# Will this change to a Trainium2 kernel pass its check?

The kernel runs 3 model parts in a row (tinystar, lstm, stablelm) on the 8 cores of one Trainium2 chip. It is written with Tile and Bass and kept as a source tree under src/, which a build step joins into one file. The check builds it, runs it in the instruction-level simulator with the race detector on, and compares the outputs with a reference. The source before the change passes.

## The change

~~~diff
--- a/src/duet.py
+++ b/src/duet.py
@@ -46,11 +46,10 @@
         project.first_rows(s, self.arena, self.c, self.ls, 6)
     def statistics(self, s):
         heads.statistics(s, self.sl)
+    def own_columns(self, s):
         load.own_input(s, self.c, self.sl, self.own)
     def turned(self, s):
         heads.turned(s, self.arena, self.c, self.sl)
-    def scaled(self, s):
-        heads.scaled(s, s.act, self.arena, self.sl, 1)
     def qkv(self, part):
         return lambda s: heads.project(s, self.arena, self.c, self.sl, part)
     def rotate(self, s):
@@ -70,13 +69,13 @@
     def pieces(self):
         low, high = (0, 1), (2, 3)
         return (
-            (self.second_drive, self.by_step(2), self.by_step(3), self.own_inputs(0), self.turn(2), self.late(3), self.drive(1, low), self.warm(2),
-             self.turn(2)),
+            (self.second_drive, self.by_step(2), self.by_step(3), self.own_inputs(0), self.turn(2), self.late(3), self.drive(1, low), self.turn(2)),
             (self.drive(1, high), self.by_step(4), self.by_step(5), self.own_inputs(1), self.columns, self.late(3), self.drive(2, low)),
-            (self.product(0), self.first_rows, self.turn(3), self.late(3), self.turned_rows(0), self.drive(2, high), self.turn(1), self.warm(2)),
-            (self.statistics, self.by_step(6), self.by_step(7), self.late(3), self.own_inputs(2), self.drive(3, low)),
-            (self.drive(3, high), self.scaled, self.turn(4), self.late(3), self.own_inputs(3), self.qkv(0)),
-            (self.turn(4), self.late(4), self.qkv(1), self.rotate, self.qkv(2)),
+            (self.product(0), self.drive(2, (2,)), self.first_rows, self.turn(3), self.late(3), self.drive(2, (3,)), self.turned_rows(0),
+             self.turn(3)),
+            (self.statistics, self.by_step(6), self.by_step(7), self.late(3), self.own_inputs(2), self.drive(3, (0, 1, 2))),
+            (self.drive(3, (3,)), self.turn(4), self.late(3), self.own_inputs(3), self.own_columns, self.qkv(0), self.turn(2)),
+            (self.turn(4), self.late(4), self.qkv(1), self.rotate),
             (self.product(1), self.queries, self.decode.prepare, self.late(4), self.turn(4), self.scores(0), self.turned_rows(1),
              self.scores(1), self.rows(0)),
             (self.late(5), self.product(2), self.rows(1), self.exp, self.turn(4), self.scores(2), self.weigh(0), self.weigh(1),
@@ -107,7 +106,6 @@
                 norm.power(lanes, c, sl, self.exchange.cc.last_trigger)
                 with Section(lanes, "centre") as s:
                     self.turned(s)
-                    self.turn(4)(s)
         self.mix()
         for half in range(2):
             self.exchange.gather(sl.mixall[half][:].rearrange("p r u b -> p r (u b)"), sl.mixt[half][:].rearrange("p u b -> p (u b)"))
@@ -134,10 +132,11 @@
             d.mix(s, 1)
             d.take(s, 0)
             d.take(s, 1)
+            self.qkv(2)(s)
+            self.turned_rows(3)(s)
             d.finish(s, 0)
-            self.turned_rows(3)(s)
+            d.spread(s, 3)
             d.mix(s, 2)
-            d.spread(s, 3)
             d.mix(s, 3)
             d.new_weights(s, 1)
             d.take(s, 2)
--- a/src/stablelm/attend.py
+++ b/src/stablelm/attend.py
@@ -127,6 +127,7 @@
         n = s.pe.mark(last)
         heads = lambda t: t.rearrange("p (h e) -> p h e", e=E)
         new = heads(p.qkv[rows, 2 * OWN:])
+        s.claim(s.dve, "qkv")
         s.dve.wait_self()
         s.dve.mark(nc.vector.tensor_tensor(heads(p.mix32[rows, :]), new, p.stat[rows, 6, :].unsqueeze(2).to_broadcast([64, HEADS, E]), Alu.mult))
         s.dve.wait_self()
--- a/src/stablelm/heads.py
+++ b/src/stablelm/heads.py
@@ -12,9 +12,9 @@
     s.done(s.dve, p.mv, p.rstd, p.xn, p.x)
     for h in range(2):
         n = norm.turn(s, c, 6 + h, arena.bank16(6 + h), [p.xn[:, k * P:(k + 1) * P] for k in range(4 * h, 4 * h + 4)], ready[h])
-        if h == 0:
-            s.dve.wait(s.pe, n)
-            scaled(s, s.dve, arena, p, 0)
+        lane = (s.dve, s.act)[h]
+        lane.wait(s.pe, n)
+        scaled(s, lane, arena, p, h)
     s.done(s.pe, p.xn, c.ident, arena.pairs[3])
 def scaled(s, lane, arena, p, h):
     ps = arena.bank16(6 + h)
@@ -22,22 +22,19 @@
         i = k % 4
         norm.scale(s, lane, p.ht[:, k, :], ps[:, i * P:(i + 1) * P], p.vec[:, k:k + 1], p.vec[:, KT + k:KT + k + 1])
     s.give(6 + h, lane)
-    s.give("ht", lane)
     s.done(lane, p.ht, p.vec, arena.pairs[3])
 def project(s, arena, c, p, n):
     nc = s.lanes.nc
     bank, cols = 6 + n % 2, slice(n * OWN, (n + 1) * OWN)
     s.claim(s.pe, bank)
     ps = arena.bank(bank)[:, 0:OWN]
-    order = (*range(4), *range(8, 12), *range(4, 8), *range(12, 16))
-    for k in order:
-        if k == 4:
-            s.claim(s.pe, "ht")
+    for k in range(KT):
         nc.tensor.matmul(ps, lhsT=p.ht[:, k, :], rhs=p.w[n][:, k, :], start=k == 0, stop=False)
     k = s.pe.mark(nc.tensor.matmul(ps, lhsT=c.ones[:, 0:P], rhs=p.bias[:, cols], start=False, stop=True))
     s.give(p.w[n].name, s.pe, k)
     lane = s.dve if n % 2 else s.act
     s.give(bank, lane, moves.copy_after(s, lane, p.qkv[:, cols], ps, (s.pe, k)))
+    s.give("qkv", lane)
     s.hand(s.pe, p.ht)
     s.done(s.pe, p.w[n], p.bias, c.ones, arena.pairs[3])
     s.done(lane, p.qkv, arena.pairs[3])
--- a/src/stablelm/plan.py
+++ b/src/stablelm/plan.py
@@ -44,7 +44,7 @@
         self.conv = dead.take("sl_conv", [P, 2, P], F32)
         assert dead.at <= arena.region("const", skip=11 * KB).at
         self.ht = arena.region("act", skip=26112).take("sl_ht", [P, KT, P], BF16)
-        late = arena.region("act", skip=26112)
+        late = arena.region("act", skip=16 * KB)
         self.m1 = late.take("sl_m1", [P, HEADS, P], BF16)
         self.mix32 = late.take("sl_mix32", [P, OWN], F32)
         self.mixb = late.take("sl_mixb", [P, OWN], BF16)
~~~

## Review

The change moves the late region in plan.py, drops the "ht" claim, adds a "qkv" claim and reorders pieces in duet.py. This call reads src/stablelm/plan.py: what lies at the act region from 16 KB on, and which tiles does late place there?

~~~text
$ cat -n src/stablelm/plan.py | sed -n '1,80p'
1	from src.common.types import BF16, F32, P
2	from src.stablelm.config import BATCH, CHUNK, GROUPS, HALF, HEADS, KT, OWN, PER, ROT, RUN
3	KB = 1024
4	VALUES = (("ring", 18 * KB), ("ring", 27 * KB), ("ring", 36 * KB), ("ring", 45 * KB), ("raw", 0), ("ring", 0), ("keys", 0), ("keys", 8 * KB))
5	class Plan:
6	    def __init__(self, arena):
7	        const = arena.region("const", skip=14 * KB + 512)
8	        self.rows = const.take("sl_rows", [2 * KT, P], BF16)
9	        self.vec = const.take("sl_vec", [P, 2 * KT], F32)
10	        self.bias = const.take("sl_bias", [1, 3 * OWN], BF16)
11	        self.cs16 = const.take("sl_cs16", [P, 4, ROT], BF16)
12	        self.cs = const.take("sl_cs", [P, 4, ROT], F32)
13	        self.stack = const.take("sl_stack", [P, OWN // HEADS], BF16)
14	        self.place = const.take("sl_place", [P, PER], F32)
15	        self.quarter = const.take("sl_quarter", [P, GROUPS], F32)
16	        self.w = [arena.region("ring", skip=skip * KB).take(f"sl_w{n}", [P, KT, OWN], BF16) for n, skip in (("q", 0), ("k", 9), ("v", 54))]
17	        self.w_o = arena.region("ring", skip=9 * KB).take("sl_w_o", [P, KT, OWN], BF16)
18	        keys = arena.region("keys")
19	        self.keys = [keys.take(f"sl_k{i}", [P, CHUNK, P, 2], BF16) for i in range(BATCH // CHUNK)]
20	        keys = arena.region("keys", skip=P)
21	        self.raw = [keys.take(f"sl_raw{i}", [P, CHUNK, RUN], BF16) for i in range(BATCH // CHUNK)]
22	        places = [(name, skip + at) for name, skip in VALUES for at in (0, 4 * KB)]
23	        self.values = [arena.region(name, skip=skip).take(f"sl_v{i}", [P, CHUNK, RUN], BF16) for i, (name, skip) in enumerate(places)]
24	        early = arena.region("act")
25	        self.x = early.take("sl_x", [P, 8, P], BF16)
26	        self.xown = early.take("sl_xown", [P, OWN], BF16)
27	        self.st = early.take("sl_st", [P, 2, 6], F32)
28	        self.mv = early.take("sl_mv", [P, 2], F32)
29	        self.rstd = early.take("sl_rstd", [P, 1], F32)
30	        self.stat = early.take("sl_stat", [P, 8, GROUPS], F32)
31	        early = arena.region("act", skip=3 * KB)
32	        self.qkv = early.take("sl_qkv", [P, 3 * OWN], F32)
33	        self.rot = early.take("sl_rot", [P, 2, 8 * 2 * ROT], F32)
34	        self.qd = early.take("sl_qd", [P, OWN], BF16)
35	        self.qx = early.take("sl_qx", [P, 2, HEADS, BATCH], BF16)
36	        late = arena.region("act", skip=8 * KB)
37	        self.y2all = [late.take(f"sl_y2all{i}", [P, 8, OWN], BF16) for i in range(2)]
38	        self.xn = arena.region("act", skip=43904).take("sl_xn", [P, HALF], BF16)
39	        dead = arena.region("const", skip=2 * KB)
40	        self.scores = dead.take("sl_scores", [P, GROUPS, P], F32)
41	        self.back = dead.take("sl_back", [P, GROUPS, P], BF16)
42	        self.weights = dead.take("sl_weights", [P, GROUPS, P], BF16)
43	        self.px = [dead.take(f"sl_px{g}", [P, 2, 8, PER], BF16) for g in range(GROUPS)]
44	        self.conv = dead.take("sl_conv", [P, 2, P], F32)
45	        assert dead.at <= arena.region("const", skip=11 * KB).at
46	        self.ht = arena.region("act", skip=26112).take("sl_ht", [P, KT, P], BF16)
47	        late = arena.region("act", skip=26112)
48	        self.m1 = late.take("sl_m1", [P, HEADS, P], BF16)
49	        self.mix32 = late.take("sl_mix32", [P, OWN], F32)
50	        self.mixb = late.take("sl_mixb", [P, OWN], BF16)
51	        self.mixt = [late.take(f"sl_mixt{i}", [P, 2, P // 2], BF16) for i in range(2)]
52	        self.y2 = late.take("sl_y2", [P, OWN], BF16)
53	        late = arena.region("act", skip=30 * KB)
54	        self.mixall = [late.take(f"sl_mixall{i}", [P, 8, 2, P // 2], BF16) for i in range(2)]
~~~

The late tiles sl_m1, sl_mix32, sl_mixb, sl_mixt and sl_y2 move from act 26112 to act 16 KB; sl_y2all starts at 8 KB. Which constants set the sizes, and is 16 KB above the end of sl_y2all and of sl_qx?

~~~text
$ cat -n src/stablelm/config.py | sed -n '1,60p'
1	BATCH, D, HEADS, E, PAST = 128, 2048, 4, 64, 128
2	HALF = D // 2
3	KT = D // 128
4	OWN = HEADS * E
5	RUN = 4 * E
6	GROUPS, PER = 4, 32
7	CHUNK = 8
8	PARTS = PER // CHUNK
9	ROT = 8
10	EPS = 1e-6
11	SCALE = 0.125
~~~

This call reads src/duet.py: in which order are the changed pieces run?

~~~text
$ cat -n src/duet.py | sed -n '1,80p'
1	from src.common import norm
2	from src.common.order import Section
3	from src.common.types import Act
4	from src.common.warm import warm
5	from src.lstm import cell, project, start, steps
6	from src.lstm.config import EARLY
7	from src.stablelm import attend, heads, load, output
8	class Duet:
9	    def __init__(self, lanes, arena, c, ls, sl, keys, stream, exchange, ins, vectors):
10	        self.lanes, self.arena, self.c, self.ls, self.sl, self.stream, self.exchange = lanes, arena, c, ls, sl, stream, exchange
11	        self.keys, self.decode = keys, attend.Decode(lanes.nc, arena, c, sl)
12	        self.own, self.vectors, self.ins = lanes.dma(), vectors, ins
13	    def turn(self, n):
14	        return lambda s: self.keys.turn(s, n)
15	    def pump(self, n):
16	        return lambda s: self.stream.pump(s, n)
17	    def late(self, n):
18	        def piece(s):
19	            s.sp.wait(s.dve, s.dve.n)
20	            self.stream.pump(s, n)
21	        return piece
22	    def drive(self, i, quarters, step=(0, 1)):
23	        return lambda s: cell.drive(s, self.arena, self.c, self.ls, i, quarters, step)
24	    def second_drive(self, s):
25	        s.pe.wait(s.dve, s.dve.n)
26	        self.drive(0, range(4), (1,))(s)
27	    def columns(self, s):
28	        load.columns(s, self.arena, self.c, self.sl, 4)
29	    def warm(self, n):
30	        def piece(s):
31	            warm(s, self.arena, 5, self.c.ident[:], self.ls.w_back[:, 0, :], n)
32	            s.done(s.pe, self.c.ident)
33	        return piece
34	    def by_step(self, n):
35	        return lambda s: s.give(("inputs", n // 2), s.dve, cell.by_step(s, s.dve, self.ls, n // 2, n % 2))
36	    def own_inputs(self, i):
37	        def piece(s):
38	            s.sp.wait(s.dve, s.dve.n)
39	            project.own_columns(s, self.c, self.ls, i, self.own)
40	        return piece
41	    def product(self, i):
42	        return lambda s: project.product(s, self.arena, self.c, self.ls, i, 7)
43	    def turned_rows(self, i):
44	        return lambda s: project.turned(s, self.arena, self.c, self.ls, i, 7)
45	    def first_rows(self, s):
46	        project.first_rows(s, self.arena, self.c, self.ls, 6)
47	    def statistics(self, s):
48	        heads.statistics(s, self.sl)
49	        load.own_input(s, self.c, self.sl, self.own)
50	    def turned(self, s):
51	        heads.turned(s, self.arena, self.c, self.sl)
52	    def scaled(self, s):
53	        heads.scaled(s, s.act, self.arena, self.sl, 1)
54	    def qkv(self, part):
55	        return lambda s: heads.project(s, self.arena, self.c, self.sl, part)
56	    def rotate(self, s):
57	        heads.rotate(s, self.sl)
58	    def queries(self, s):
59	        heads.spread(s, self.arena, self.c, self.sl, self.decode)
60	    def scores(self, g):
61	        return lambda s: self.decode.scores(s, g)
62	    def rows(self, *groups):
63	        return lambda s: self.decode.rows(s, *groups)
64	    def exp(self, s):
65	        self.c.table(s, Act.Exp)
66	    def weigh(self, g):
67	        return lambda s: self.decode.weigh(s, g)
68	    def spread(self, g):
69	        return lambda s: self.decode.spread(s, g)
70	    def pieces(self):
71	        low, high = (0, 1), (2, 3)
72	        return (
73	            (self.second_drive, self.by_step(2), self.by_step(3), self.own_inputs(0), self.turn(2), self.late(3), self.drive(1, low), self.warm(2),
74	             self.turn(2)),
75	            (self.drive(1, high), self.by_step(4), self.by_step(5), self.own_inputs(1), self.columns, self.late(3), self.drive(2, low)),
76	            (self.product(0), self.first_rows, self.turn(3), self.late(3), self.turned_rows(0), self.drive(2, high), self.turn(1), self.warm(2)),
77	            (self.statistics, self.by_step(6), self.by_step(7), self.late(3), self.own_inputs(2), self.drive(3, low)),
78	            (self.drive(3, high), self.scaled, self.turn(4), self.late(3), self.own_inputs(3), self.qkv(0)),
79	            (self.turn(4), self.late(4), self.qkv(1), self.rotate, self.qkv(2)),
80	            (self.product(1), self.queries, self.decode.prepare, self.late(4), self.turn(4), self.scores(0), self.turned_rows(1),
~~~

This call reads the rest of src/duet.py: which calls surround the centre section, mix and take?

~~~text
$ cat -n src/duet.py | sed -n '81,160p'
81	             self.scores(1), self.rows(0)),
82	            (self.late(5), self.product(2), self.rows(1), self.exp, self.turn(4), self.scores(2), self.weigh(0), self.weigh(1),
83	             self.turned_rows(2), self.scores(3), self.rows(2, 3), self.spread(0), self.spread(1)),
84	        )
85	    def sends(self):
86	        ls, sl, gather = self.ls, self.sl, self.exchange.gather
87	        inputs = lambda n: lambda: start.send_inputs(ls, self.exchange, n)
88	        rows = lambda i: lambda: self.outputs.rows(self.exchange, ls, i)
89	        tokens = lambda: self.outputs.tokens(self.exchange, ls)
90	        return ((inputs(4), inputs(5)), (inputs(6),), (lambda: gather(sl.x[:], ls.first[:]), inputs(7)), (), (rows(0),), (), (rows(1),),
91	                (rows(2), tokens))
92	    def run(self, outputs):
93	        self.outputs = outputs
94	        lanes, arena, c, ls, sl = self.lanes, self.arena, self.c, self.ls, self.sl
95	        for n in range(EARLY):
96	            start.send_inputs(ls, self.exchange, n, hold=n == 1)
97	        with Section(lanes, "start_state") as s:
98	            start.start_state(s, arena, c, ls)
99	            c.table(s, Act.Sigmoid)
100	            load.small(s, self.ins, sl, self.vectors)
101	            s.sp.wait(s.act, s.act.n)
102	            self.stream.pump(s, 2)
103	            self.keys.turn(s, 4)
104	        for n, (pieces, sends) in enumerate(zip(self.pieces(), self.sends())):
105	            steps.run(lanes, arena, c, ls, n, self.exchange, pieces, sends)
106	            if n == 3:
107	                norm.power(lanes, c, sl, self.exchange.cc.last_trigger)
108	                with Section(lanes, "centre") as s:
109	                    self.turned(s)
110	                    self.turn(4)(s)
111	        self.mix()
112	        for half in range(2):
113	            self.exchange.gather(sl.mixall[half][:].rearrange("p r u b -> p r (u b)"), sl.mixt[half][:].rearrange("p u b -> p (u b)"))
114	        outputs.rows(self.exchange, ls, 3)
115	        outputs.store_tokens()
116	        for i in range(4):
117	            outputs.store_rows(i)
118	        for half in range(2):
119	            output.run(lanes, arena, sl, half)
120	            rows = slice(half * 64, half * 64 + 64)
121	            self.exchange.to_first(sl.y2all[half][rows], sl.y2[rows], lambda r: sl.y2all[half][rows, r, :])
122	        for half in range(2):
123	            outputs.store_last(sl.y2all[half], half)
124	    def mix(self):
125	        d = self.decode
126	        with Section(self.lanes, "mix") as s:
127	            self.stream.pump(s, len(self.stream.loads) - self.stream.sent)
128	            d.weigh(s, 2)
129	            d.weigh(s, 3)
130	            self.product(3)(s)
131	            d.mix(s, 0)
132	            d.new_weights(s, 0)
133	            d.spread(s, 2)
134	            d.mix(s, 1)
135	            d.take(s, 0)
136	            d.take(s, 1)
137	            d.finish(s, 0)
138	            self.turned_rows(3)(s)
139	            d.mix(s, 2)
140	            d.spread(s, 3)
141	            d.mix(s, 3)
142	            d.new_weights(s, 1)
143	            d.take(s, 2)
144	            d.take(s, 3)
145	            d.finish(s, 1)
~~~

The change edits scaled and project in src/stablelm/heads.py. This call reads its lines 1 to 80: which engines write sl_ht, sl_qkv and sl_xn, and who waits for them?

~~~text
$ cat -n src/stablelm/heads.py | sed -n '1,80p'
1	from src.common import moves, norm
2	from src.common.types import P, Alu, Axis
3	from src.stablelm.config import BATCH, E, EPS, GROUPS, HEADS, KT, OWN, PER, ROT
4	def halves(p):
5	    x = p.x[:].rearrange("b r n -> b (r n)")
6	    return [x[:, h * 512:(h + 1) * 512] for h in range(2)]
7	def statistics(s, p):
8	    norm.stats(s, halves(p), p, EPS)
9	    s.done(s.dve, p.x)
10	def turned(s, arena, c, p):
11	    ready = [norm.centre(s, p.xn[:, h * 512:(h + 1) * 512], x, p) for h, x in enumerate(halves(p))]
12	    s.done(s.dve, p.mv, p.rstd, p.xn, p.x)
13	    for h in range(2):
14	        n = norm.turn(s, c, 6 + h, arena.bank16(6 + h), [p.xn[:, k * P:(k + 1) * P] for k in range(4 * h, 4 * h + 4)], ready[h])
15	        if h == 0:
16	            s.dve.wait(s.pe, n)
17	            scaled(s, s.dve, arena, p, 0)
18	    s.done(s.pe, p.xn, c.ident, arena.pairs[3])
19	def scaled(s, lane, arena, p, h):
20	    ps = arena.bank16(6 + h)
21	    for k in (*range(4 * h, 4 * h + 4), *range(8 + 4 * h, 12 + 4 * h)):
22	        i = k % 4
23	        norm.scale(s, lane, p.ht[:, k, :], ps[:, i * P:(i + 1) * P], p.vec[:, k:k + 1], p.vec[:, KT + k:KT + k + 1])
24	    s.give(6 + h, lane)
25	    s.give("ht", lane)
26	    s.done(lane, p.ht, p.vec, arena.pairs[3])
27	def project(s, arena, c, p, n):
28	    nc = s.lanes.nc
29	    bank, cols = 6 + n % 2, slice(n * OWN, (n + 1) * OWN)
30	    s.claim(s.pe, bank)
31	    ps = arena.bank(bank)[:, 0:OWN]
32	    order = (*range(4), *range(8, 12), *range(4, 8), *range(12, 16))
33	    for k in order:
34	        if k == 4:
35	            s.claim(s.pe, "ht")
36	        nc.tensor.matmul(ps, lhsT=p.ht[:, k, :], rhs=p.w[n][:, k, :], start=k == 0, stop=False)
37	    k = s.pe.mark(nc.tensor.matmul(ps, lhsT=c.ones[:, 0:P], rhs=p.bias[:, cols], start=False, stop=True))
38	    s.give(p.w[n].name, s.pe, k)
39	    lane = s.dve if n % 2 else s.act
40	    s.give(bank, lane, moves.copy_after(s, lane, p.qkv[:, cols], ps, (s.pe, k)))
41	    s.hand(s.pe, p.ht)
42	    s.done(s.pe, p.w[n], p.bias, c.ones, arena.pairs[3])
43	    s.done(lane, p.qkv, arena.pairs[3])
44	def rotate(s, p):
45	    nc = s.lanes.nc
46	    x = p.qkv[:, 0:2 * OWN].rearrange("p (h t r) -> p h t r", h=2 * HEADS, r=ROT)[:, :, 0:2, :]
47	    a, b = (p.rot[:, i, :].rearrange("p (h t r) -> p h t r", t=2, r=ROT) for i in range(2))
48	    s.dve.wait_self()
49	    s.dve.mark(nc.vector.tensor_tensor(a, x, p.cs[:, 0:2, :].unsqueeze(1).to_broadcast([P, 2 * HEADS, 2, ROT]), Alu.mult))
50	    for t in range(2):
51	        one = p.cs[:, 2 + t:3 + t, :].to_broadcast([P, 2 * HEADS, ROT])
52	        s.dve.mark(nc.vector.tensor_tensor(b[:, :, t, :], x[:, :, 1 - t, :], one, Alu.mult))
53	    s.dve.wait_self()
54	    n = s.dve.mark(nc.vector.tensor_tensor(x, a, b, Alu.add))
55	    s.dve.wait_self()
56	    q, k = p.qkv[:, 0:OWN], p.qkv[:, OWN:2 * OWN]
57	    s.dve.mark(nc.vector.tensor_tensor(k, q, k, Alu.mult))
58	    s.dve.wait_self()
59	    s.dve.mark(nc.vector.tensor_reduce(p.stat[:, 7, :], k.rearrange("p (h e) -> p h e", e=E), axis=Axis.X, op=Alu.add))
60	    moves.copy_after(s, s.act, p.qd[:], q, (s.dve, n))
61	    s.done(s.dve, p.qkv, p.rot, p.cs, p.stat)
62	    s.done(s.act, p.qkv, p.qd)
63	def regroup(s, p, ps, values, out, picks, rows=slice(0, P)):
64	    nc, n = s.lanes.nc, rows.stop - rows.start
65	    spread = p.conv[:, picks, 0:n].rearrange("p (c j) -> p c j", j=PER)
66	    cols = n // PER
67	    first = rows.start // PER
68	    wide = values[:, first:first + cols].unsqueeze(2).to_broadcast([P, cols, PER])
69	    k = s.dve.mark(nc.vector.tensor_tensor(spread, wide, p.place[:].unsqueeze(1).to_broadcast([P, cols, PER]), Alu.mult))
70	    s.pe.wait(s.dve, k)
71	    k = s.pe.mark(nc.tensor.matmul(ps[rows, 0:GROUPS], lhsT=p.conv[:, picks, 0:n], rhs=p.quarter[:], start=True, stop=True))
72	    k = moves.copy_after(s, s.dve, out[rows], ps[rows, 0:GROUPS], (s.pe, k))
73	    s.done(s.pe, p.conv, p.quarter)
74	    s.done(s.dve, p.conv, p.place, p.stat)
75	    return k
76	def spread(s, arena, c, p, decode):
77	    cleared = s.dve.mark(s.lanes.nc.vector.memset(p.qx[:], 0.0))
78	    ps = arena.bank16(6)[:, 0:2 * P]
79	    s.claim(s.pe, 6)
80	    n = moves.turn(s, c, ps, [p.qd[:, t::2] for t in range(2)])
~~~

The sizes give sl_y2all 8192 to 16384 and the moved tiles 16384 to 19968 of act; sl_ht stays at 26112. This call reads src/common/order.py: how do give, claim, done and hand order accesses within and between Sections?

~~~text
$ cat -n src/common/order.py | sed -n '1,75p'
1	class Lane:
2	    def __init__(self, engine, sem):
3	        self.engine, self.sem, self.n, self.seen = engine, sem, 0, {}
4	    def mark(self, inst, by=1):
5	        inst.then_inc(self.sem, by)
6	        self.n += by
7	        return self.n
8	    def wait(self, other, n):
9	        if n > self.seen.get(other, 0):
10	            self.engine.wait_ge(other.sem, n)
11	            self.seen[other] = n
12	    def wait_self(self):
13	        self.wait(self, self.n)
14	class Lanes:
15	    def __init__(self, tc, dmas):
16	        nc = tc.nc
17	        self.tc, self.nc = tc, nc
18	        self.spare = [tc.alloc_semaphore(f"dma{i}") for i in range(dmas)]
19	        self.pe = Lane(nc.tensor, tc.alloc_semaphore("lane_pe"))
20	        self.act = Lane(nc.scalar, tc.alloc_semaphore("lane_act"))
21	        self.dve = Lane(nc.vector, tc.alloc_semaphore("lane_dve"))
22	        self.pool = Lane(nc.gpsimd, tc.alloc_semaphore("lane_pool"))
23	        self.sp = Lane(nc.sync, None)
24	        self.dmas = []
25	    def dma(self):
26	        lane = Lane(None, self.spare.pop(0))
27	        self.dmas.append(lane)
28	        return lane
29	class Section:
30	    def __init__(self, lanes, name):
31	        self.lanes, self.name, self.keys, self.credits, self.arrivals = lanes, name, {}, {}, {}
32	        self.ends, self.hands, self.banks = {}, [], {}
33	        self.pe, self.act, self.dve, self.pool, self.sp = lanes.pe, lanes.act, lanes.dve, lanes.pool, lanes.sp
34	    def _all(self):
35	        return [self.pe, self.act, self.dve, self.pool, self.sp, *self.lanes.dmas]
36	    def __enter__(self):
37	        for lane in self._all():
38	            lane.n, lane.seen = 0, {}
39	        self.guard = self.lanes.tc.tile_critical(name=self.name, done=self.keys)
40	        self.guard.__enter__()
41	        return self
42	    def done(self, lane, *tensors):
43	        self.banks.update({(lane, t.name): (lane.n, t) for t in tensors if t.name.startswith("banks")})
44	        self.ends.setdefault(lane, {}).update((t.name, t) for t in tensors if not t.name.startswith("banks"))
45	    def hand(self, lane, *tensors, skip=0):
46	        self.hands.append((lane, lane.n + skip, tensors))
47	    def early(self, lane, *tensors):
48	        lane.engine.clobber_nop([lane.engine.lower_ap(t[:]) for t in tensors])
49	    def give(self, what, lane, n=None):
50	        self.credits.setdefault(what, []).append((lane, lane.n if n is None else n))
51	    def claim(self, lane, *what):
52	        for one in what:
53	            for other, n in self.credits.pop(one, ()):
54	                lane.wait(other, n)
55	    def arrived(self, lane, tensor):
56	        for dma, n in self.arrivals.get(tensor.name, ()):
57	            lane.wait(dma, n)
58	    def load(self, lane, out, in_, *tensors, engine=None, run=None):
59	        cap = {"max_dma_last_dim": run} if run else {}
60	        n = lane.mark((engine or self.lanes.nc.sync).dma_start(out=out, in_=in_, **cap), 16)
61	        if tensors:
62	            self.done(lane, *tensors)
63	        return n
64	    def __exit__(self, *args):
65	        if args[0] is None:
66	            for (lane, _), (n, bank) in self.banks.items():
67	                self.keys.setdefault((lane.sem, n), []).append(bank[:])
68	            for lane, n, tensors in self.hands:
69	                self.keys.setdefault((lane.sem, min(n, lane.n)), []).extend(t[:] for t in tensors)
70	            for lane in self._all():
71	                if lane.n:
72	                    self.keys.setdefault((lane.sem, lane.n), []).extend(t[:] for t in self.ends.get(lane, {}).values())
73	        return self.guard.__exit__(*args)
~~~

Other tiles may lie in act from 16384 to 19968, where the moved tiles now go. This call greps src for each use of the act region and of the region function.

~~~text
$ grep -rnE 'region\(' src
src/tinystar/start.py:30:    gap = arena.region("act", skip=36 * 1024).take("gap", [P, 2 * P], F32)
src/tinystar/plan.py:6:        act = arena.region("act")
src/tinystar/plan.py:10:        act = arena.region("act", skip=12 * 1024)
src/tinystar/plan.py:29:        self.tokens = arena.region("act", skip=37 * 1024).take("ts_tokens", [P, D], BF16)
src/tinystar/plan.py:30:        const = arena.region("const", skip=2048)
src/tinystar/plan.py:32:        late = arena.region("act", skip=43904)
src/tinystar/plan.py:40:        ring = arena.region("ring")
src/common/arena.py:31:    def region(self, name, skip=0):
src/common/consts.py:7:        region = arena.region("const")
src/lstm/plan.py:5:        early = arena.region("act", skip=3072)
src/lstm/plan.py:7:        act = arena.region("act", skip=12 * 1024)
src/lstm/plan.py:19:        self.y0 = arena.region("act", skip=46080).take("y0", [P, FT * P], BF16)
src/lstm/plan.py:20:        const = arena.region("const", skip=11 * 1024)
src/lstm/plan.py:24:        raw = arena.region("raw")
src/lstm/plan.py:27:        self.h0 = [arena.region("ring", skip=(8 + 9 * i) * 1024).take(f"ls_h0{i}", [SEQS, HID // 2], BF16) for i in range(2)]
src/lstm/plan.py:28:        late = arena.region("ring", skip=62 * 1024)
src/stablelm/plan.py:7:        const = arena.region("const", skip=14 * KB + 512)
src/stablelm/plan.py:16:        self.w = [arena.region("ring", skip=skip * KB).take(f"sl_w{n}", [P, KT, OWN], BF16) for n, skip in (("q", 0), ("k", 9), ("v", 54))]
src/stablelm/plan.py:17:        self.w_o = arena.region("ring", skip=9 * KB).take("sl_w_o", [P, KT, OWN], BF16)
src/stablelm/plan.py:18:        keys = arena.region("keys")
src/stablelm/plan.py:20:        keys = arena.region("keys", skip=P)
src/stablelm/plan.py:23:        self.values = [arena.region(name, skip=skip).take(f"sl_v{i}", [P, CHUNK, RUN], BF16) for i, (name, skip) in enumerate(places)]
src/stablelm/plan.py:24:        early = arena.region("act")
src/stablelm/plan.py:31:        early = arena.region("act", skip=3 * KB)
src/stablelm/plan.py:36:        late = arena.region("act", skip=8 * KB)
src/stablelm/plan.py:38:        self.xn = arena.region("act", skip=43904).take("sl_xn", [P, HALF], BF16)
src/stablelm/plan.py:39:        dead = arena.region("const", skip=2 * KB)
src/stablelm/plan.py:45:        assert dead.at <= arena.region("const", skip=11 * KB).at
src/stablelm/plan.py:46:        self.ht = arena.region("act", skip=26112).take("sl_ht", [P, KT, P], BF16)
src/stablelm/plan.py:47:        late = arena.region("act", skip=26112)
src/stablelm/plan.py:53:        late = arena.region("act", skip=30 * KB)
~~~

This call reads src/stablelm/attend.py from line 81 on: what orders take, finish and the new claim of "qkv"?

~~~text
$ cat -n src/stablelm/attend.py | sed -n '81,160p'
81	        for h in range(HEADS):
82	            rows = slice(h * PER, (h + 1) * PER)
83	            moves.copy(s, s.dve if h < 2 else s.act, out[rows, h], src[rows])
84	        for lane in (s.act, s.dve):
85	            self.note(s, lane, "spread", g)
86	            s.done(lane, p.stat, p.weights, p.back, p.px[g])
87	    def mix(self, s, g):
88	        nc, p, bank = self.nc, self.p, MIX[g]
89	        s.claim(s.pe, bank)
90	        self.follow(s, s.pe, "spread", g)
91	        ps = self.arena.bank(bank)[:, 0:8 * PER]
92	        for b in range(g * PER, (g + 1) * PER):
93	            values, at = p.values[b // CHUNK], b % PER * 8
94	            s.arrived(s.pe, values)
95	            for pair in range(2):
96	                last = nc.tensor.matmul(ps[:, at:at + 8], lhsT=values[:, b % CHUNK, pair * P:(pair + 1) * P], rhs=p.px[g][:, pair, :, b % PER],
97	                                        start=at == 0 and pair == 0, stop=b % PER == PER - 1 and pair == 1, skip_group_check=True)
98	        s.pe.mark(last)
99	        self.note(s, s.pe, "mixed", g)
100	        s.done(s.pe, p.px[g], self.arena.pairs[bank // 2], *p.values[PARTS * g:PARTS * (g + 1)])
101	    def take(self, s, g):
102	        p, pair = self.p, self.arena.pairs[MIX[g] // 2]
103	        src = self.arena.bank(MIX[g])[:, 0:8 * PER].rearrange("p (b h s) -> p s h b", h=HEADS, s=2)
104	        for t, lane in enumerate((s.act, s.dve)):
105	            rows = slice(t * E, (t + 1) * E)
106	            self.follow(s, lane, "mixed", g)
107	            moves.copy(s, lane, p.m1[rows, :, g * PER:(g + 1) * PER], src[rows, t])
108	            self.note(s, lane, "taken", g)
109	            s.give(MIX[g], lane)
110	            s.done(lane, p.m1, pair)
111	    def new_weights(self, s, half):
112	        rows = slice(half * 64, half * 64 + 64)
113	        for g in (2 * half, 2 * half + 1):
114	            self.follow(s, s.dve, "spread", g)
115	        s.dve.wait_self()
116	        s.claim(s.pe, 6)
117	        s.give(6, s.dve, regroup(s, self.p, self.arena.bank(6), self.p.stat[:, 5, :], self.p.stat[:, 6, :], half, rows))
118	    def finish(self, s, half):
119	        nc, p = self.nc, self.p
120	        rows = slice(half * 64, half * 64 + 64)
121	        for g in (2 * half, 2 * half + 1):
122	            self.follow(s, s.pe, "taken", g)
123	        s.claim(s.pe, half)
124	        ps = self.arena.bank(half)[rows, 0:OWN]
125	        for h in range(HEADS):
126	            last = nc.tensor.matmul(ps[:, h * E:(h + 1) * E], lhsT=p.m1[:, h, rows], rhs=p.stack[:], start=h == 0, stop=h == 3, skip_group_check=True)
127	        n = s.pe.mark(last)
128	        heads = lambda t: t.rearrange("p (h e) -> p h e", e=E)
129	        new = heads(p.qkv[rows, 2 * OWN:])
130	        s.dve.wait_self()
131	        s.dve.mark(nc.vector.tensor_tensor(heads(p.mix32[rows, :]), new, p.stat[rows, 6, :].unsqueeze(2).to_broadcast([64, HEADS, E]), Alu.mult))
132	        s.dve.wait_self()
133	        s.dve.wait(s.pe, n)
134	        n = s.dve.mark(nc.vector.tensor_tensor(p.mixb[rows, :], p.mix32[rows, :], ps, Alu.add))
135	        s.claim(s.pe, 7)
136	        s.pe.wait(s.dve, n)
137	        out = self.arena.bank16(7)[:, 0:P]
138	        n = moves.turn(s, self.c, out, [p.mixb[rows, u * P:(u + 1) * P] for u in range(2)], rows)
139	        s.give(7, s.dve, moves.copy_after(s, s.dve, p.mixt[half][:].rearrange("p u b -> p (u b)"), out, (s.pe, n)))
140	        s.done(s.pe, p.m1, p.stack, p.mixb, self.c.ident, self.arena.pairs[0], self.arena.pairs[3])
141	        s.hand(s.dve, p.mixt[half])
142	        s.done(s.dve, p.mix32, p.mixb, p.stat, p.qkv, self.arena.pairs[0], self.arena.pairs[3])
~~~

src/lstm/plan.py places tiles from act 12 KB: which of them lie in 16384 to 19968 and in 26112 to 30208?

~~~text
$ cat -n src/lstm/plan.py | sed -n '1,50p'
1	from src.common.types import BF16, F32, P
2	from src.lstm.config import FT, HID, KT, PER, SEQS, STEPS
3	class Plan:
4	    def __init__(self, arena):
5	        early = arena.region("act", skip=3072)
6	        self.xt = [early.take(f"ls_xt{n}", [P, 8, FT * PER], BF16) for n in range(STEPS)]
7	        act = arena.region("act", skip=12 * 1024)
8	        self.state = [act.take(f"ls_state{i}", [P, 2, KT, SEQS], BF16) for i in range(4)]
9	        self.h0t = act.take("ls_h0t", [P, KT, SEQS], BF16)
10	        self.xs = [act.take(f"ls_xs{i}", [P, 2, FT, SEQS], BF16) for i in range(4)]
11	        self.xown = act.take("ls_xown", [P, STEPS, SEQS], BF16)
12	        self.send = [act.take(f"ls_send{i}", [P, SEQS], BF16) for i in range(2)]
13	        self.cell = [act.take(f"ls_cell{i}", [P, SEQS], F32) for i in range(2)]
14	        self.gate = act.take("ls_gate", [P, 4, SEQS], F32)
15	        self.prod = act.take("ls_prod", [P, 2, SEQS], F32)
16	        self.xsend = act.take("ls_xsend", [P, STEPS, FT, PER], BF16)
17	        self.yt = act.take("ls_yt", [P, 2, SEQS], BF16)
18	        self.y1 = [act.take(f"ls_y1{i}", [SEQS, 2, P], BF16) for i in range(4)]
19	        self.y0 = arena.region("act", skip=46080).take("y0", [P, FT * P], BF16)
20	        const = arena.region("const", skip=11 * 1024)
21	        self.w_own = const.take("ls_w_own", [P, KT, P], BF16)
22	        self.b_in = const.take("ls_b_in", [1, 4 * P], BF16)
23	        self.b_own = const.take("ls_b_own", [P, 1], F32)
24	        raw = arena.region("raw")
25	        self.w_in = raw.take("ls_w_in", [P, KT, 4 * P], BF16)
26	        self.w_back = raw.take("ls_w_back", [P, KT, 4 * P], BF16)
27	        self.h0 = [arena.region("ring", skip=(8 + 9 * i) * 1024).take(f"ls_h0{i}", [SEQS, HID // 2], BF16) for i in range(2)]
28	        late = arena.region("ring", skip=62 * 1024)
29	        self.c0 = late.take("ls_c0", [SEQS, P], BF16)
30	        self.b_row = late.take("ls_b_row", [1, P], BF16)
31	        self.first = late.take("ls_first", [P, P], BF16)
~~~

The pieces are run by steps.run. This call reads src/lstm/steps.py: where does one Section begin and end, and what do the drives and pieces stand between?

~~~text
$ cat -n src/lstm/steps.py | sed -n '1,60p'
1	from src.common.order import Section
2	from src.lstm import cell
3	def run(lanes, arena, c, p, n, exchange, pieces, after):
4	    i, t = divmod(n, 2)
5	    with Section(lanes, f"step{n}") as s:
6	        s.early(s.pe, arena.pairs[i % 2])
7	        if n == 0:
8	            state = p.h0t
9	            cell.back(s, arena, p, 0, 0, state)
10	            ready, _ = (cell.by_step(s, s.dve, p, 0, k) for k in range(2))
11	            s.pe.wait(s.dve, ready)
12	            cell.drive(s, arena, c, p, 0, (0, 1, 2), (0,))
13	            first = most = s.pe.n
14	            cell.drive(s, arena, c, p, 0, (3,), (0,))
15	            ready = s.pe.n
16	            s.done(s.pe, state)
17	        else:
18	            state = p.state[(n - 1) // 2]
19	            first, most, ready = cell.back(s, arena, p, i, t, state[:, (n - 1) % 2])
20	            s.hand(s.pe, state)
21	        cell.advance(s, arena, p, i, t, most, ready)
22	        s.sp.wait(s.pe, first)
23	        for piece in pieces:
24	            piece(s)
25	    exchange.gather(p.state[i][:, t], p.send[t][:])
26	    for piece in after:
27	        piece()
~~~

The product and turned_rows pieces are both called with bank 7. This call reads src/lstm/project.py: which tiles and which waits do product, turned, first_rows and own_columns have?

~~~text
$ cat -n src/lstm/project.py | sed -n '1,60p'
1	import concourse.bass as bass
2	from src.common import moves
3	from src.common.types import P, Alu
4	from src.lstm.config import FT, KT, SEQS
5	def own_columns(s, c, p, i, lane):
6	    src = p.xs[i][:, :, bass.ds(c.pid % FT, 1), :].rearrange("p t f b -> p t (f b)")
7	    s.load(lane, p.xown[:, 2 * i:2 * i + 2, :], src, p.xown, p.xs[i])
8	def product(s, arena, c, p, i, bank):
9	    nc = s.lanes.nc
10	    ps = arena.bank(bank)[:, 0:2 * SEQS]
11	    s.claim(s.pe, bank)
12	    for k in range(KT):
13	        last = nc.tensor.matmul(ps, lhsT=p.w_own[:, k, :], rhs=p.state[i][:, :, k, :], start=k == 0, stop=k == KT - 1)
14	    s.dve.wait(s.pe, s.pe.mark(last))
15	    n = s.dve.mark(nc.vector.scalar_tensor_tensor(p.yt[:].rearrange("p t b -> p (t b)"), ps, p.b_own[:, 0:1],
16	                                                  p.xown[:, 2 * i:2 * i + 2, :].rearrange("p t b -> p (t b)"), Alu.add, Alu.add))
17	    s.give(bank, s.dve)
18	    s.give("yt", s.dve, n)
19	    s.done(s.pe, p.w_own, p.state[i], arena.pairs[bank // 2])
20	    s.done(s.dve, p.yt, p.b_own, p.xown, arena.pairs[bank // 2])
21	def turned(s, arena, c, p, i, bank):
22	    ps = arena.bank16(bank)[0:SEQS, 0:2 * P]
23	    s.claim(s.pe, bank, "yt")
24	    n = moves.turn(s, c, ps, [p.yt[:, t, :] for t in range(2)])
25	    s.give(bank, s.act, moves.copy_after(s, s.act, p.y1[i][:].rearrange("p t u -> p (t u)"), ps, (s.pe, n)))
26	    s.done(s.pe, p.yt, c.ident, arena.pairs[bank // 2])
27	    s.hand(s.act, p.y1[i])
28	    s.done(s.act, arena.pairs[bank // 2])
29	def first_rows(s, arena, c, p, bank):
30	    ps = arena.bank16(bank)[:, 0:P]
31	    s.claim(s.pe, bank, "yt")
32	    n = moves.turn(s, c, ps, [p.yt[:].rearrange("p t b -> p (t b)")[:, 0:P]])
33	    s.give(bank, s.dve, moves.copy_after(s, s.dve, p.first[:], ps, (s.pe, n)))
34	    s.done(s.pe, p.yt)
35	    s.hand(s.dve, p.first)
~~~

The lstm sizes need the constants: what are FT, KT, SEQS, PER and STEPS, which place ls_state, ls_xs, ls_send and ls_y1?

~~~text
$ cat -n src/lstm/config.py | sed -n '1,30p'
1	STEPS, SEQS, HID = 8, 96, 1024
2	KT = HID // 128
3	FT = 6
4	FIRST_I, PER = 32, 12
5	IN, FORGET, CELL, OUT = range(4)
6	EARLY = 4
~~~

By lstm sizes (3072 per ls_state from 12288, 1536 for ls_h0t, 2304 per ls_xs) the moved tiles fall on ls_state1 and ls_state2, whose last product is before mix. Cross-section waits of Tile were not opened and stay open, as likely covered by done and hand. Does the changed kernel pass?

## Verdict

1. The V projection moves into mix, so sl_ht (act 26112 to 30208) lives longer. The next sl_mixall begins at 30720, and the late tiles move to 16384 to 19968.
2. That range lies on ls_state1 (15360 to 18432) and ls_state2 (18432 to 21504). Their products run in steps 6 and 7, and ls_state3 starts at 21504. sl_y2all ends at 16384. Peers' writes to both states arrived before those reads.
3. The claim of "ht" guarded a read in the Section that scaled half 1. Both scalings now run in centre, each after a wait for PE, and project(0) runs in step 4, behind the done of both lanes. The order across Sections by Tile was not read and is weighed as open but likely sound.
4. In mix, ACT copies V to sl_qkv, and finish makes DVE claim "qkv". Bank 6 is claimed from DVE after new_weights(0) and given back by ACT. turned_rows(3) now takes bank 7 before finish(0), which claims ACT's credit.
5. Turns total 32 as before. The sp waits in late name DVE counts already issued, so no cycle appears.
6. The outcome that weighs most is a clean run.

Forecast: passes.

## The check

~~~text
tile_stack_tinystar_lstm_stablelm.py: 35 modules, 1619 lines
Relative error of output 0 in the simulator: 4.513e-03
Relative error of output 1 in the simulator: 4.838e-03
Relative error of output 2 in the simulator: 5.945e-03
1 passed
~~~

## What the pass rests on

The check passed with relative errors from 4.513e-03 to 5.945e-03. The V projection now shares the mix Section with its reader, so no Section boundary separates ACT's copy into sl_qkv from DVE's multiply in finish. Does the kernel fail when the claim of "qkv" alone is removed?

In src/stablelm/attend.py the claim of "qkv" makes DVE wait for ACT's copy of the V projection from bank 6 into sl_qkv before finish multiplies those columns by stat column 6. The wait for PE's count n comes after that multiply, and wait_self covers DVE only. Without the claim DVE can reach the multiply once its takes are over, while PE still runs the V matmuls. It should then read columns 512 to 767 before they are written, where ls_xt bytes lay earlier.

~~~diff
--- a/src/stablelm/attend.py
+++ b/src/stablelm/attend.py
@@ -127,7 +127,6 @@
         n = s.pe.mark(last)
         heads = lambda t: t.rearrange("p (h e) -> p h e", e=E)
         new = heads(p.qkv[rows, 2 * OWN:])
-        s.claim(s.dve, "qkv")
         s.dve.wait_self()
         s.dve.mark(nc.vector.tensor_tensor(heads(p.mix32[rows, :]), new, p.stat[rows, 6, :].unsqueeze(2).to_broadcast([64, HEADS, E]), Alu.mult))
         s.dve.wait_self()
~~~

The simulator stops in mix with a bad read of sl_qkv by the DVE multiply in finish(0), reported as uninitialized or potentially conflicting with ls_xt; a RaceCondition on sl_qkv is the less likely form.

~~~text
tile_stack_tinystar_lstm_stablelm.py: 35 modules, 1618 lines
E   concourse.bass_interp.WorkerFailure: Worker process crashed during simulation: 2 (exit code 1), 3 (exit code 1), 4 (exit code 1), 5 (exit code 1), 6 (exit code 1), 7 (exit code 1), 8 (exit code 1)
E   Worker 2 raised RuntimeError: Attempt to read data for sbuf tensor timed_kernel/sl_qkv_246 (id: 159) accessed memory that's potentially conflicting with
E     - timed_kernel/ls_xt1_140 (debug: Some(OpDebugInfo(OpDebugInfoData { op_name: None, tensorizer_id: None, filename: Some("tile_stack_tinystar_lstm_stablelm.py"), lineno: Some(40), bass_funcname: Some("common_arena__Arena.place"), kernel_name: Some("test_tile_stack_tinystar_lstm_stablelm:timed_kernel"), 
E     - timed_kernel/ls_xt2_141 (debug: Some(OpDebugInfo(OpDebugInfoData { op_name: None, tensorizer_id: None, filename: Some("tile_stack_tinystar_lstm_stablelm.py"), lineno: Some(40), bass_funcname: Some("common_arena__Arena.place"), kernel_name: Some("test_tile_stack_tinystar_lstm_stablelm:timed_kernel"), 
E    [len(self.mem_ids) = 190]
E   caused by RuntimeError: in instruction I-4205: OpDebugInfo(OpDebugInfoData { op_name: None, tensorizer_id: None, filename: Some("tile_stack_tinystar_lstm_stablelm.py"), lineno: Some(686), bass_funcname: Some("stablelm_attend__Decode.finish"), kernel_name: Some("test_tile_stack_tinystar_lstm_stablelm:timed_kernel"), 
E   (The other workers' errors are in this exception's `raised`, and on stderr.)
1 failed
~~~

## Why

The change moves the V projection, `qkv(2)`, into the mix Section. There ACT copies bank 6 into columns 512 to 767 of `sl_qkv`, and DVE multiplies those columns in `finish` (`src/stablelm/attend.py`). The give of "qkv" in `heads.project` and the claim in `finish` make DVE wait on ACT's semaphore. With both, the kernel passed; with the claim alone removed, worker 2 stopped in `finish` on a read of `sl_qkv` potentially conflicting with `ls_xt1` and `ls_xt2`. The runs do not isolate the late tiles' move to act 16 KB, the scaling in centre or the split drives.

In this kernel, `finish`'s read of V held with the copy in an earlier Section (the source before the change) or in its own Section with the claim, and failed in its own Section without it.

Read before the verdict: src/stablelm/plan.py:1-80, src/stablelm/config.py:1-60, src/duet.py:1-80, src/duet.py:81-160, src/stablelm/heads.py:1-80, src/common/order.py:1-75, src/stablelm/attend.py:81-160, src/lstm/plan.py:1-50, src/lstm/steps.py:1-60, src/lstm/project.py:1-60, src/lstm/config.py:1-30.
